# Will this change to a Trainium2 kernel pass its check?

The kernel runs 3 model parts in a row (unet, rnnt, qwen05) on the 8 cores of one Trainium2 chip. It is written with Tile and Bass and kept as a source tree under src/, which a build step joins into one file. The check builds it, runs it in the instruction-level simulator with the race detector on, and compares the outputs with a reference. The source before the change passes.

## The change

~~~diff
--- /dev/null
+++ b/src/common/weave.py
@@ -0,0 +1,11 @@
+def weave(main, side, pattern):
+    chains = {"m": main, "s": side}
+    for name in pattern.replace(" ", ""):
+        next(chains[name], None)
+    for chain in (main, side):
+        for _ in chain:
+            pass
+def through(chain):
+    for _ in chain:
+        pass
+
--- a/src/qwen/attention.py
+++ b/src/qwen/attention.py
@@ -46,10 +46,12 @@
         for i in range(EACH):
             for g in range(GROUPS):
                 self.scores(i, g)
+            yield
             for g in range(GROUPS):
                 self.turned(i, g)
+            yield
             self.mixed(i)
-        return self.mix
+        yield
 def add_attention(k, l, h, x, mix, name):
     nc, out = k.nc, k.sb(name, [P, TILES, OWN], F32)
     ps = k.ps("qo_ps", [P, TILES, OWN], bank=4)
--- a/src/qwen/feed.py
+++ b/src/qwen/feed.py
@@ -1,4 +1,5 @@
 from src.common.exchange import gather, scatter
+from src.common.matmul import accumulate
 from src.common.norm import over_rows, over_tiles
 from src.common.shapes import ACT, ALU, BF16, CORES, F32, P
 from src.qwen.config import OWN, TILES, TOKENS, UNIT_TILES
@@ -11,39 +12,42 @@
     every = k.sb(f"h_all{h}", [P, CORES, TILES * OWN], BF16)
     gather(k, every[:], out[:].rearrange("p t n -> p (t n)"), "R p f -> S p R f", stream=f"rows_of_{h}")
     return every
-def units(k, l, h, every):
-    nc, hid = k.nc, k.sb(f"hid{h}", [P, len(UNIT_TILES), TOKENS], BF16)
-    rows, first = every[:].rearrange("p r (t n) -> p t r n", t=TILES), None
+def units(k, l, h, every, hid):
+    nc, rows = k.nc, every[:].rearrange("p r (t n) -> p t r n", t=TILES)
     for m, size in enumerate(UNIT_TILES):
         ps = k.ps("unit_ps", [P, 2, CORES, OWN], bank=m % 2)
         for n, name in enumerate(("gate", "up")):
             w = k.stream[f"qwen_{name}{l}"]
-            for t in range(TILES):
-                mm = nc.tensor.matmul(ps[:size, n], lhsT=w[:, t, m * P : m * P + size], rhs=rows[:, t], start=t == 0, stop=t == TILES - 1)
-                first = first or mm
+            mm = accumulate(nc, ps[:size, n], ((w[:, t, m * P : m * P + size], rows[:, t]) for t in range(TILES)))
         gate = k.sb(f"gate{m % 2}", [P, TOKENS], F32)
         flat = ps[:size].rearrange("p n r t -> p n (r t)")
         nc.scalar.activation(out=gate[:size], in_=flat[:, 0], func=ACT.Tanh, scale=0.5)
         nc.vector.scalar_tensor_tensor(out=gate[:size], in0=gate[:size], scalar=1.0, in1=flat[:, 0], op0=ALU.add, op1=ALU.mult)
         nc.vector.tensor_tensor(out=hid[:size, m, :], in0=gate[:size], in1=flat[:, 1], op=ALU.mult)
-    return hid, first
-def add_units(k, l, h, x, hid, name):
+        if m == 0:
+            k.stream.window(f"units{l}{h}", mm)
+        yield
+def shares(k, l, h, hid):
     nc, w = k.nc, k.stream[f"qwen_down{l}"]
     part = k.sb(f"part{h}", [P, CORES, TILES * OWN], BF16)
-    by_tile, first = part[:].rearrange("p r (t n) -> p t r n", t=TILES), None
-    for m in range(TILES):
-        ps = k.ps("wd_ps", [P, CORES, OWN], bank=2 + m % 2)
-        for t, size in enumerate(UNIT_TILES):
-            mm = nc.tensor.matmul(ps[:], lhsT=w[:size, t, m * P : (m + 1) * P], rhs=hid[:size, t].rearrange("p (r n) -> p r n", r=CORES),
-                                  start=t == 0, stop=t == len(UNIT_TILES) - 1)
-            first = first or mm
-        (nc.scalar.copy if m % 2 else nc.vector.tensor_copy)(by_tile[:, m], ps[:])
+    by_tile = part[:].rearrange("p r (t n) -> p t r n", t=TILES)
+    for a in range(0, TILES, 2):
+        b = min(a + 2, TILES)
+        ps = k.ps("wd_ps", [P, 2, CORES, OWN], bank=2 + a // 2 % 2)
+        for m in range(a, b):
+            accumulate(nc, ps[:, m - a], ((w[:size, t, m * P : (m + 1) * P], hid[:size, t].rearrange("p (r n) -> p r n", r=CORES))
+                                          for t, size in enumerate(UNIT_TILES)))
+        (nc.scalar.copy if a // 2 % 2 else nc.vector.tensor_copy)(by_tile[:, a:b], ps[:, : b - a])
+        if b < TILES:
+            yield
     parts = k.sb(f"parts{h}", [P, CORES, TILES * OWN], BF16)
     scatter(k, parts[:], part[:], "R p S f -> S p R f", stream=f"parts{h}")
-    tot = k.ps("tot_ps", [P, TILES * OWN], bank=6)
-    for r in range(CORES):
-        nc.tensor.matmul(tot[:], lhsT=k.consts.half[:], rhs=parts[:, r, :], start=r == 0, stop=r == CORES - 1)
+    yield
+    return parts
+def add_shares(k, h, x, parts, name):
+    nc, tot = k.nc, k.ps("tot_ps", [P, TILES * OWN], bank=6)
+    accumulate(nc, tot[:], ((k.consts.half[:], parts[:, r, :]) for r in range(CORES)))
     out = k.sb(name, [P, TILES, OWN], F32)
     nc.vector.tensor_tensor(out=out[:], in0=tot[:].rearrange("p (t n) -> p t n", t=TILES), in1=x[:], op=ALU.add)
-    return out, first
+    return out
 
--- a/src/qwen/layer.py
+++ b/src/qwen/layer.py
@@ -1,12 +1,14 @@
 from src.qwen import load
 from src.qwen.attention import Attention, add_attention, value_tiles
-from src.qwen.config import HALVES, LAYERS
-from src.qwen.feed import add_units, spread_rows, units
+from src.common.shapes import BF16, P
+from src.qwen.config import HALVES, LAYERS, TOKENS, UNIT_TILES
+from src.qwen.feed import add_shares, shares, spread_rows, units
 from src.qwen.project import project_half
 from src.qwen.rows import first_rows, result
 class Qwen:
     def __init__(self, k, pid):
-        self.k, self.x, self.queries, self.every, self.tables = k, [None] * HALVES, {}, {}, load.Tables(k, pid)
+        self.k, self.x, self.queries, self.every, self.sent, self.parts = k, [None] * HALVES, {}, {}, {}, {}
+        self.tables = load.Tables(k, pid)
         self.keys, self.values = ([[None] * HALVES for _ in range(LAYERS)] for _ in range(2))
     def prepare(self):
         self.tables.prepare(self.k)
@@ -20,15 +22,17 @@
         self.keys[l][h], self.values[l][h], first = every, *value_tiles(k, h, every)
         k.stream.window(f"keys{l}{h}", first)
         attention = Attention(k, h, q, self.keys[l][: h + 1], self.values[l][: h + 1], self.tables)
-        self.x[h] = add_attention(k, l, h, self.x[h], attention.run(), f"q_xb{h}")
-        self.last_act = attention.last
-        self.rows = spread_rows(k, l, h, self.x[h], self.vec)
-        return self.rows
-    def feed(self, l, h, rows):
-        hid, first = units(self.k, l, h, rows)
-        self.k.stream.window(f"units{l}{h}", first)
-        self.x[h], first = add_units(self.k, l, h, self.x[h], hid, f"q_xa{h}")
-        self.k.stream.window(f"down{l}{h}", first)
-    def end(self, h):
-        result(self.k, h, self.x[h])
+        yield from attention.run()
+        self.x[h] = add_attention(k, l, h, self.x[h], attention.mix, f"q_xb{h}")
+        yield
+        self.sent[h] = spread_rows(k, l, h, self.x[h], self.vec)
+        yield
+    def feed(self, l, h):
+        hid = self.k.sb(f"hid{h}", [P, len(UNIT_TILES), TOKENS], BF16)
+        yield from units(self.k, l, h, self.sent[h], hid)
+        self.parts[h] = yield from shares(self.k, l, h, hid)
+    def settle(self, h):
+        self.x[h] = add_shares(self.k, h, self.x[h], self.parts[h], f"q_xa{h}")
+    def result(self, h):
+        return result(self.k, h, self.x[h])
 
--- a/src/qwen/rows.py
+++ b/src/qwen/rows.py
@@ -11,6 +11,5 @@
     k.nc.vector.tensor_copy(y2[:], x[:])
     rows = Rows(k, 2, h, OWN, CH)
     rows.turn(y2)
-    rows.send()
-    rows.store(k.nc.sync)
+    return rows
 
--- a/src/rnnt/layer.py
+++ b/src/rnnt/layer.py
@@ -6,7 +6,7 @@
 from src.rnnt.steps import Recurrence, biases, drive, first_state
 class Rnnt:
     def __init__(self, k, pid):
-        self.k, self.rows, self.vec_rows, self.b_in, self.first = k, [], load.vectors(k), load.gate_bias(k), load.first_state(k, pid)
+        self.k, self.rows, self.y1, self.vec_rows, self.b_in, self.first = k, [], {}, load.vectors(k), load.gate_bias(k), load.first_state(k, pid)
     def prepare(self):
         self.vec = columns(self.k, "rnnt_vec", self.vec_rows, bank=7)
         self.state, self.cell = first_state(self.k, self.first)
@@ -19,7 +19,9 @@
         self.recurrence.steps(first, last)
     def finish(self, h):
         x = add_states(self.k, h, self.x, self.trail, self.vec)
-        y1, rows = mlp(self.k, h, x, layer_norm(self.k, x, self.vec), self.vec)
+        yield
+        normed = yield from layer_norm(self.k, x, self.vec)
+        yield
+        self.y1[h], rows = yield from mlp(self.k, h, x, normed, self.vec)
         self.rows.append(rows)
-        return y1
 
--- a/src/rnnt/mlp.py
+++ b/src/rnnt/mlp.py
@@ -17,6 +17,7 @@
     nc.vector.tensor_copy(xb[:], x[:])
     tot = column_sums(k, "ln_ps", xb, bank=6)
     nc.vector.scalar_tensor_tensor(out=c[:], in0=over_tiles(tot[:], TILES), scalar=-1.0 / CH, in1=x[:], op0=ALU.mult, op1=ALU.add)
+    yield
     sq = k.sb("r_sq", [P, TILES, HALF], BF16)
     nc.scalar.activation(out=sq[:], in_=c[:], func=ACT.Square)
     var = column_sums(k, "ln_ps", sq, bank=6)
@@ -24,6 +25,7 @@
     nc.vector.tensor_scalar(out=v[:], in0=var[:], scalar1=1.0 / CH, scalar2=EPS, op0=ALU.mult, op1=ALU.add)
     nc.gpsimd.tensor_tensor(out=c[:], in0=c[:], in1=over_rows(vec["g_m"], HALF), op=ALU.mult)
     rsqrt(nc, y[:], v[:], t[:])
+    yield
     nc.vector.tensor_tensor(out=c[:], in0=c[:], in1=over_tiles(y[:], TILES), op=ALU.mult)
     h = k.sb("r_h", [P, TILES, HALF], BF16)
     nc.vector.tensor_tensor(out=h[:], in0=c[:], in1=over_rows(vec["b_m"], HALF), op=ALU.add)
@@ -37,6 +39,7 @@
         part, bias = hid[:, a * half : (a + 1) * half, :], vec["b_mup"][:, a * half : (a + 1) * half]
         nc.vector.tensor_tensor(out=part, in0=ps[:], in1=over_rows(bias, HALF), op=ALU.add)
         nc.vector.tensor_scalar(out=part, in0=part, scalar1=0.0, scalar2=None, op0=ALU.max)
+    yield
     nc.gpsimd.tensor_tensor(out=x[:], in0=x[:], in1=over_rows(vec["b_mdown"], HALF), op=ALU.add)
     ps = k.ps("down_ps", [P, TILES, HALF], bank=7)
     for m in range(TILES):
--- a/src/schedule.py
+++ b/src/schedule.py
@@ -1,6 +1,7 @@
 from src.common.consts import Consts
 from src.common.order import by_hand
 from src.common.stream import Stream
+from src.common.weave import through, weave
 from src.qwen.layer import Qwen
 from src.qwen.load import loads as qwen_loads
 from src.rnnt.layer import Rnnt
@@ -23,26 +24,36 @@
         y0, rows0 = unet.run()
         rnnt.begin(y0)
         rnnt.steps(0, 2)
+        rows0.turn(y0)
         rows0.send()
-        qwen.begin(A, rnnt.finish(A))
+        through(rnnt.finish(A))
+        qwen.begin(A, rnnt.y1[A])
         qwen.project(0, A)
         rnnt.steps(2, 4)
-    sent_a = qwen.attend(0, A)
-    qwen.begin(B, rnnt.finish(B))
-    qwen.project(0, B)
-    sent_b = qwen.attend(0, B)
-    qwen.feed(0, A, sent_a)
-    qwen.project(1, A)
-    sent_a = qwen.attend(1, A)
-    qwen.feed(0, B, sent_b)
-    for rows in rnnt.rows:
-        rows.send()
-    qwen.project(1, B)
-    sent_b = qwen.attend(1, B)
-    qwen.feed(1, A, sent_a)
-    qwen.end(A)
-    for rows in (rows0, *rnnt.rows):
-        rows.store(k.nc.scalar, qwen.last_act)
-    qwen.feed(1, B, sent_b)
-    qwen.end(B)
+        weave(qwen.attend(0, A), rnnt.finish(B), "ms ms ms ms mmm")
+        qwen.begin(B, rnnt.y1[B])
+        qwen.project(0, B)
+        rows0.store(k.nc.sync)
+        weave(qwen.feed(0, A), qwen.attend(0, B), "mmm s m s m s m s m s")
+        for rows in rnnt.rows:
+            rows.send()
+        qwen.settle(A)
+        qwen.project(1, A)
+        weave(qwen.feed(0, B), qwen.attend(1, A), "mm s m s m s m s m s m s")
+        for rows in rnnt.rows:
+            rows.store(k.nc.sync)
+        qwen.settle(B)
+        qwen.project(1, B)
+        weave(qwen.feed(1, A), qwen.attend(1, B), "mmm s m s m s m s m s")
+        qwen.settle(A)
+        ends = [qwen.result(A)]
+        chain = qwen.feed(1, B)
+        next(chain)
+        ends[0].send()
+        through(chain)
+        ends[0].store(k.nc.sync)
+        qwen.settle(B)
+        ends.append(qwen.result(B))
+        ends[1].send()
+        ends[1].store(k.nc.scalar)
 
--- a/src/unet/output.py
+++ b/src/unet/output.py
@@ -9,7 +9,5 @@
         project(nc, ps[:], k.stream["unet_o"], m, mix)
         nc.vector.scalar_tensor_tensor(out=y0[:, m, :], in0=ps[:], scalar=vec["b_o"][:, m : m + 1], in1=x2[:, m, :],
                                        op0=ALU.add, op1=ALU.add)
-    rows = Rows(k, 0, "", OWN, CH)
-    rows.turn(y0)
-    return y0, rows
+    return y0, Rows(k, 0, "", OWN, CH)
 
~~~

## Review

The diff moves the units window into feed.py, where units passes what accumulate returns for the up product of m == 0 instead of the first matmul, and the down windows disappear. Which lines of src/ define window, name its keys, and place tiles or banks for them?

~~~text
$ grep -rnE 'window|by_hand|last_act|bank=' src
src/qwen/layer.py:21:        k.stream.window(f"keys{l}{h}", first)
src/qwen/layer.py:24:        self.last_act = attention.last
src/qwen/layer.py:29:        self.k.stream.window(f"units{l}{h}", first)
src/qwen/layer.py:31:        self.k.stream.window(f"down{l}{h}", first)
src/qwen/feed.py:9:    factor = row_factor(k, h, x, bank=5)
src/qwen/feed.py:18:        ps = k.ps("unit_ps", [P, 2, CORES, OWN], bank=m % 2)
src/qwen/feed.py:35:        ps = k.ps("wd_ps", [P, CORES, OWN], bank=2 + m % 2)
src/qwen/feed.py:43:    tot = k.ps("tot_ps", [P, TILES * OWN], bank=6)
src/qwen/project.py:23:    ps = k.ps("kv_ps", [P, 2, OWN], bank=5)
src/qwen/project.py:30:    rot_ps = k.ps("krot_ps", [P, 1, OWN], bank=6)
src/qwen/project.py:42:    nc, ps = k.nc, k.ps("q_ps", [P, TILES, OWN], bank=7)
src/qwen/project.py:47:    rot_ps = k.ps("qrot_ps", [P, PER, OWN], bank=6)
src/qwen/project.py:54:    factor = row_factor(k, h, x, bank=7)
src/qwen/attention.py:6:    nc, ps = k.nc, k.ps("vt_ps", [P, EACH, P], bank=6, dtype=BF16)
src/qwen/attention.py:21:        w, ps = h * EACH + i, k.ps("qs_ps", [ROWS, WINDOWS, CORES, RUN], bank=4 + g)
src/qwen/attention.py:33:        turn(k, self.p.pop((i, g)), self.h * EACH + i + 1, k.ps("qpt_ps", [P, WINDOWS, ROWS], bank=6, dtype=BF16), self.pt[i, g],
src/qwen/attention.py:37:        ps, pair = k.ps("qmix_ps", [ROWS, GROUPS, D], bank=7), k.sb(f"q_pair{self.h}", [ROWS, GROUPS, D], BF16)
src/qwen/attention.py:42:        back = k.ps("qback_ps", [P, ROWS], bank=7, dtype=BF16)
src/qwen/attention.py:55:    ps = k.ps("qo_ps", [P, TILES, OWN], bank=4)
src/qwen/load.py:29:    ps = k.ps("trig_ps", [P, 2, own], bank=6, dtype=BF16)
src/qwen/load.py:58:        self.vec, self.trig, self.rot = columns(k, "qwen_vec", self.vec_rows, bank=7), trig(k, self.trig_rows), rotation(k)
src/schedule.py:2:from src.common.order import by_hand
src/schedule.py:10:from src.windows import WINDOWS
src/schedule.py:15:    with by_hand(k):
src/schedule.py:45:        rows.store(k.nc.scalar, qwen.last_act)
src/common/norm.py:12:    ps = k.ps(name, [P, rows], bank=bank)
src/common/warm.py:7:    ps = k.ps("warm_ps", [P, 4, P], bank=BANK, dtype=F32)
src/common/output.py:7:    def turn(self, y, bank=7):
src/common/output.py:10:        ps = k.ps("out_ps", [self.own, tiles, P], bank=bank, dtype=BF16)
src/common/stream.py:23:    def __init__(self, k, loads, windows):
src/common/stream.py:25:        self.loads, self.windows = {load.name: load for load in loads}, dict(windows)
src/common/stream.py:27:    def window(self, name, gate=None):
src/common/stream.py:28:        for load in self.windows.pop(name, "").split():
src/common/order.py:9:    if other is not None and not k.by_hand:
src/common/order.py:12:def by_hand(k):
src/common/order.py:15:        k.by_hand = True
src/common/order.py:17:        k.by_hand = False
src/common/vectors.py:20:    ps = k.ps("vec_ps", [P, P], bank=bank, dtype=BF16)
src/common/groupnorm.py:16:        ps = k.ps("groups_ps", [P, 3, P], bank=j % 4)
src/common/groupnorm.py:34:    ps = k.ps("gn_ps", [P, tiles, CORES, 2, 2], bank=bank)
(68 lines in all)
~~~

window is defined at src/common/stream.py:27 and pops names from src/windows; banks are listed, 40 of 68 lines. Removed down windows may leave loads never started, and the units gate comes later. How does the stream start, place and order loads?

~~~text
$ cat -n src/common/stream.py | sed -n '1,60p'
1	from src.common.arena import RING, lay
2	from src.common.order import behind
3	from src.common.shapes import BF16, P
4	SEMS = 12
5	def wide(n, tiles):
6	    return n * tiles * 2
7	FIRST = [(f"{c}_{tap}", wide(640, 5)) for c in ("c1", "c2") for tap in range(3)] + [("unet_" + n, wide(640, 5)) for n in "kvqo"]
8	FIRST += [("rnnt_in", wide(2560, 5)), ("rnnt_back", wide(2560, 5)), ("rnnt_o", wide(640, 5)), ("rnnt_mup", wide(1280, 5)), ("rnnt_mdown", wide(640, 10))]
9	FIRST += [(f"qwen_{n}{l}", wide(128, 7)) for l in range(2) for n in "kv"]
10	SECOND = [(f"qwen_{n}{l}", wide(c, t)) for l in range(2) for n, c, t in (("q", 896, 7), ("o", 896, 7), ("gate", 608, 7), ("up", 608, 7), ("down", 896, 5))]
11	PLACES = lay(*RING, FIRST) | lay(*RING, SECOND)
12	class Load:
13	    def __init__(self, name, tiles, n, pieces):
14	        self.name, self.tiles, self.n, self.pieces = name, tiles, n, pieces
15	def matrix(name, w):
16	    (rows, n), pieces = w.shape, []
17	    full, rest = divmod(rows, P)
18	    pieces.append(((slice(0, P), slice(0, full)), w[: full * P, :].rearrange("(t p) n -> p t n", p=P)))
19	    if rest:
20	        pieces.append(((slice(0, rest), slice(full, full + 1)), w[full * P :, :].rearrange("(t p) n -> p t n", t=1)))
21	    return Load(name, full + (rest > 0), n, pieces)
22	class Stream:
23	    def __init__(self, k, loads, windows):
24	        self.k, self.tiles, self.count = k, {}, 0
25	        self.loads, self.windows = {load.name: load for load in loads}, dict(windows)
26	        self.sems = [k.tc.alloc_semaphore(f"stream_{n}") for n in range(SEMS)]
27	    def window(self, name, gate=None):
28	        for load in self.windows.pop(name, "").split():
29	            self._send(self.loads[load], gate)
30	    def _send(self, load, gate):
31	        k, tc = self.k, self.k.tc
32	        w = self.tiles[load.name] = k.sb("w_" + load.name, [P, load.tiles, load.n], BF16, at=PLACES[load.name])
33	        sem = self.sems[self.count % SEMS]
34	        self.count += 1
35	        with tc.tile_critical(name="load_" + load.name, done={(sem, 16 * len(load.pieces)): [w]}):
36	            behind(k, tc.active_crit_inst, gate)
37	            for index, src in load.pieces:
38	                k.nc.sync.dma_start(out=w[index], in_=src).then_inc(sem, 16)
39	    def __getitem__(self, name):
40	        return self.tiles[name]
~~~

stream.py:27-38 shows that window drops an unknown key silently, that a load starts only when its key is called, that 12 semaphores rotate by count, and that the gate goes to behind. schedule.py:10 imports WINDOWS from src/windows. Which key starts each load, and does any load sit under the removed down keys?

~~~text
$ grep -rnE '"|WINDOWS' src/windows.py
1:WINDOWS = {
2:    "start": "c1_0 c1_1",
3:    "norm1": "c1_2 c2_0 c2_1",
4:    "norm2": "c2_2 unet_k unet_v",
5:    "norm3": "unet_q",
6:    "values": "rnnt_in unet_o rnnt_back rnnt_o rnnt_mup rnnt_mdown qwen_k0 qwen_v0 qwen_q0 qwen_o0",
7:    "keys00": "qwen_gate0 qwen_up0 qwen_down0",
8:    "units00": "qwen_k1 qwen_v1 qwen_q1 qwen_o1",
9:    "keys10": "qwen_gate1 qwen_up1 qwen_down1",
~~~

windows.py shows no load under a down key, but units00 starts qwen_k1, qwen_v1, qwen_q1 and qwen_o1. Hazard one: feed(0, A) now runs before attend(0, B) has used qwen_o0, so a new load may share its bytes. stream.py:1 names arena: what are RING and lay, and what else is placed?

~~~text
$ cat -n src/common/arena.py | sed -n '1,70p'
1	from src.common.shapes import F32, P, nbytes
2	RING = 0, 154368
3	KEEP = 154368, 158528
4	ACTS = 158528, 212480
5	BANK = 2048
6	def lay(start, end, items):
7	    out, at = {}, start
8	    for name, size in items:
9	        out[name], at = at, at + (size + 31) // 32 * 32
10	    assert at <= end, f"plan needs {at - end} bytes more"
11	    return out
12	class Arena:
13	    def __init__(self, sbuf, psum, plan):
14	        self.sbuf, self.psum, self.plan = sbuf, psum, plan
15	    def sb(self, name, shape, dtype=F32, at=None):
16	        at = self.plan[name] if at is None else at
17	        return self.sbuf.tile(list(shape), dtype, name=name, tag=name, offset=at)
18	    def ps(self, name, shape, bank, dtype=F32):
19	        cols = 1
20	        for n in shape[1:]:
21	            cols *= n
22	        assert shape[0] <= P and bank * BANK + cols * nbytes(dtype) <= 8 * BANK, name
23	        return self.psum.tile(list(shape), dtype, name=name, tag=f"{name}{bank}", offset=bank * BANK)
~~~

arena.py and stream.py:7-11 lay SECOND linearly: qwen_o0 ends at 2*12544=25088, qwen_q1 begins at 2*12544+2*8512+8960=51072, so units00 does not meet qwen_o0. Activations without at use self.plan (arena.py:16). Following the names hid, part and parts of the diff, which bytes does src/qwen/plan.py give them and which tiles share them?

~~~text
$ cat -n src/qwen/plan.py | sed -n '1,70p'
1	from src.common.arena import ACTS, lay
2	SHARED = ACTS[0], ACTS[0] + 14976
3	REST = SHARED[1], ACTS[1]
4	ITEMS = []
5	for h in range(2):
6	    ITEMS += [(f"{name}{h}", size) for name, size in (
7	        ("q_xa", 896), ("q_xb", 896), ("q_xg", 896), ("q_sq", 448), ("q_v", 128), ("q_y", 128), ("q_t", 128), ("q_h", 448),
8	        ("kv_t", 256), ("kv_b", 128), ("k_cos", 128), ("k_sin", 128), ("kv_send", 128), ("kv_all", 1024), ("v_keys", 512),
9	        ("q_q", 448), ("q_mix", 448), ("q_pair", 256), ("h_all", 3584), ("hid", 2560), ("qp", 1024), ("qpt", 896), ("qw_max", 32), ("qw_sum", 32), ("gate", 1024), ("rows1", 1280))]
10	ITEMS += [("q_f", 896), ("q_b", 448), ("q_cos", 896), ("q_sin", 896)]
11	PLAN = lay(*SHARED, [(f"{name}{h}", 3584) for h in range(2) for name in ("part", "parts")]) | lay(*REST, ITEMS)
12	for h in range(2):
13	    PLAN[f"q_out{h}"] = PLAN[f"q_h{h}"]
14	    PLAN[f"rows2{h}"] = PLAN[f"h_all{h}"]
15	    PLAN[f"v_flat{h}"] = PLAN[f"q_xg{h}"]
~~~

src/qwen/plan.py gives q_f, q_b, q_cos and q_sin one place each and its other listed names two numbered places, puts rows2 on h_all and q_out on q_h of the same h, and puts part and parts into SHARED. Hazard two: the diff delays rows0.turn(y0) and spreads turn, send and store. From common/output.py (printed by the first grep): which tiles and queues do these three use?

~~~text
$ cat -n src/common/output.py | sed -n '1,50p'
1	from src.common.exchange import gather
2	from src.common.order import queued
3	from src.common.shapes import BF16, CORES, P, RUN
4	class Rows:
5	    def __init__(self, k, n, part, own, ch):
6	        self.k, self.n, self.part, self.own, self.ch, self.name = k, n, part, own, ch, f"rows{n}{part}"
7	    def turn(self, y, bank=7):
8	        k, tiles = self.k, self.ch // P
9	        self.rows = k.sb(self.name, [self.own, self.ch], BF16)
10	        ps = k.ps("out_ps", [self.own, tiles, P], bank=bank, dtype=BF16)
11	        for t in range(tiles):
12	            k.nc.tensor.transpose(ps[:, t, :], y[:, t, :], k.consts.ident[:])
13	        k.nc.vector.tensor_copy(self.rows[:], ps[:].rearrange("p t c -> p (t c)"))
14	    def send(self):
15	        self.every = self.k.nc.dram_tensor(self.name, [self.own // RUN, CORES, RUN, self.ch], BF16)
16	        gather(self.k, self.every[:, :, :, :], self.rows[:], "R (i s) c -> S i R s c", stream="rows", s=RUN)
17	    def store(self, engine, after=None):
18	        first = self.own * CORES * int(self.part or 0)
19	        out = self.k.outs[self.n][first : first + self.own * CORES, :].rearrange("(i r s) c -> i r s c", r=CORES, s=RUN)
20	        dma = engine.dma_start(out=out, in_=self.every[:, :, :, :])
21	        queued(self.k, dma.ins, after)
~~~

output.py:6-21 shows that turn takes tile rows0 and bank 7, reads y0 at its call, and that send goes through gather with stream "rows" to DRAM and store reads that DRAM on the given engine. From import line 1: how do gather and scatter of exchange.py count, wait and order their semaphores?

~~~text
$ cat -n src/common/exchange.py | sed -n '1,70p'
1	from src.common.shapes import CORES
2	ALL = [list(range(CORES))]
3	def gather(k, dst, src, pattern, stream="main", **sizes):
4	    _send(k, dst, src, stream, sizes, repeat=pattern)
5	def scatter(k, dst, src, pattern, stream="main", **sizes):
6	    _send(k, dst, src, stream, sizes, rearrange=pattern)
7	def _send(k, dst, src, stream, sizes, **word):
8	    with k.tc.collective(replica_groups=ALL, shared_outs=[dst], sems=1, stream=stream) as cc:
9	        (recv,) = cc.sems
10	        inc = cc.remote_dma_broadcast_einops(dst, src, remote_sem=recv, sizes=sizes or None, **word)
11	        cc.wait_inc(recv, inc, acquire=[dst])
~~~

exchange.py:7-11 shows one semaphore and one acquire per collective, with the stream passed on; the engine is not shown. Hazard three: finish(B) interleaves with attend(0, A), so rnnt tiles may share bytes with live qwen tiles, and y0 must outlive rnnt.steps(0, 2). Where do the plans of src/ lay these, and which streams are used?

~~~text
$ grep -rnE 'PLAN|lay\(|ITEMS|SHARED|REST|KEEP|EACH =|OWN, |"y0"|"r_|, stream=|"rows|_x[12]"|^ +\("|\), \("' src
src/qwen/config.py:4:EACH = WINDOWS // HALVES
src/qwen/feed.py:4:from src.qwen.config import OWN, TILES, TOKENS, UNIT_TILES
src/qwen/feed.py:12:    gather(k, every[:], out[:].rearrange("p t n -> p (t n)"), "R p f -> S p R f", stream=f"rows_of_{h}")
src/qwen/feed.py:42:    scatter(k, parts[:], part[:], "R p S f -> S p R f", stream=f"parts{h}")
src/qwen/project.py:5:from src.qwen.config import CH, EACH, EPS, OWN, PER, RUN, TILES
src/qwen/project.py:33:    gather(k, every[:], send[:].rearrange("p n t -> p (n t)"), "R p f -> S p R f", stream=f"kv{h}")
src/qwen/rows.py:3:from src.qwen.config import CH, OWN, TILES
src/qwen/rows.py:12:    rows = Rows(k, 2, h, OWN, CH)
src/qwen/plan.py:2:SHARED = ACTS[0], ACTS[0] + 14976
src/qwen/plan.py:3:REST = SHARED[1], ACTS[1]
src/qwen/plan.py:4:ITEMS = []
src/qwen/plan.py:6:    ITEMS += [(f"{name}{h}", size) for name, size in (
src/qwen/plan.py:7:        ("q_xa", 896), ("q_xb", 896), ("q_xg", 896), ("q_sq", 448), ("q_v", 128), ("q_y", 128), ("q_t", 128), ("q_h", 448),
src/qwen/plan.py:8:        ("kv_t", 256), ("kv_b", 128), ("k_cos", 128), ("k_sin", 128), ("kv_send", 128), ("kv_all", 1024), ("v_keys", 512),
src/qwen/plan.py:9:        ("q_q", 448), ("q_mix", 448), ("q_pair", 256), ("h_all", 3584), ("hid", 2560), ("qp", 1024), ("qpt", 896), ("qw_max", 32), ("qw_sum", 32), ("gate", 1024), ("rows1", 1280))]
src/qwen/plan.py:10:ITEMS += [("q_f", 896), ("q_b", 448), ("q_cos", 896), ("q_sin", 896)]
src/qwen/plan.py:11:PLAN = lay(*SHARED, [(f"{name}{h}", 3584) for h in range(2) for name in ("part", "parts")]) | lay(*REST, ITEMS)
src/qwen/plan.py:13:    PLAN[f"q_out{h}"] = PLAN[f"q_h{h}"]
src/qwen/plan.py:14:    PLAN[f"rows2{h}"] = PLAN[f"h_all{h}"]
src/qwen/plan.py:15:    PLAN[f"v_flat{h}"] = PLAN[f"q_xg{h}"]
src/qwen/attention.py:4:from src.qwen.config import EACH, GROUPS, OWN, PER, ROWS, RUN, TILES, WINDOWS
src/main.py:9:PLAN = consts.PLAN | unet_plan.PLAN | rnnt_plan.PLAN | qwen_plan.PLAN
src/main.py:18:        run(Kernel(tc, ins, outs, Arena(sbuf, psum, PLAN)))
src/common/output.py:6:        self.k, self.n, self.part, self.own, self.ch, self.name = k, n, part, own, ch, f"rows{n}{part}"
src/common/output.py:16:        gather(self.k, self.every[:, :, :, :], self.rows[:], "R (i s) c -> S i R s c", stream="rows", s=RUN)
src/common/arena.py:3:KEEP = 154368, 158528
src/common/arena.py:6:def lay(start, end, items):
src/common/stream.py:8:FIRST += [("rnnt_in", wide(2560, 5)), ("rnnt_back", wide(2560, 5)), ("rnnt_o", wide(640, 5)), ("rnnt_mup", wide(1280, 5)), ("rnnt_mdown", wide(640, 10))]
src/common/stream.py:10:SECOND = [(f"qwen_{n}{l}", wide(c, t)) for l in range(2) for n, c, t in (("q", 896, 7), ("o", 896, 7), ("gate", 608, 7), ("up", 608, 7), ("down", 896, 5))]
src/common/stream.py:11:PLACES = lay(*RING, FIRST) | lay(*RING, SECOND)
src/common/consts.py:1:from src.common.arena import KEEP, lay
src/common/consts.py:3:PLAN = lay(*KEEP, [("ident", 256), ("half", 256), ("ones", 256), ("twice", 256), ("b_in", 256), ("warm", 32), ("unet_vec", 272), ("unet_vec_rows", 256), ("rnnt_vec", 256), ("rnnt_vec_rows", 256),
src/common/consts.py:4:                   ("qwen_vec", 256), ("qwen_vec_rows", 256), ("edges", 32), ("rot", 256), ("spread", 224), ("mask", 256), ("trig", 512)])
src/common/exchange.py:3:def gather(k, dst, src, pattern, stream="main", **sizes):
src/common/exchange.py:5:def scatter(k, dst, src, pattern, stream="main", **sizes):
src/common/exchange.py:8:    with k.tc.collective(replica_groups=ALL, shared_outs=[dst], sems=1, stream=stream) as cc:
src/rnnt/layer.py:4:from src.rnnt.config import OWN, TILES
src/rnnt/mlp.py:7:    nc, out, rows = k.nc, k.sb(f"r_x{h}", [P, TILES, HALF], F32), slice(h * HALF, (h + 1) * HALF)
src/rnnt/mlp.py:16:    xb, c = k.sb("r_xb", [P, TILES, HALF], BF16), k.sb("r_c", [P, TILES, HALF], F32)
src/rnnt/mlp.py:20:    sq = k.sb("r_sq", [P, TILES, HALF], BF16)
(75 lines in all)
~~~

main.py:9 joins four plans and mlp.py:7-20 names r_x, r_xb, r_c and r_sq; those lines did not show where r_ tiles, y0 and rows0 lie. Streams kv, rows_of and parts are per h, while "rows" is shared. From main.py:9: which offsets do the rnnt and unet plans give, against REST from 158528+14976=173504?

~~~text
$ grep -rnE '", [0-9]+\)|ACTS|[^ ]PLAN\[|PLAN = |lay\(|y0 = |y0, |import rnnt_plan|= max\(' src
src/qwen/plan.py:1:from src.common.arena import ACTS, lay
src/qwen/plan.py:2:SHARED = ACTS[0], ACTS[0] + 14976
src/qwen/plan.py:3:REST = SHARED[1], ACTS[1]
src/qwen/plan.py:7:        ("q_xa", 896), ("q_xb", 896), ("q_xg", 896), ("q_sq", 448), ("q_v", 128), ("q_y", 128), ("q_t", 128), ("q_h", 448),
src/qwen/plan.py:8:        ("kv_t", 256), ("kv_b", 128), ("k_cos", 128), ("k_sin", 128), ("kv_send", 128), ("kv_all", 1024), ("v_keys", 512),
src/qwen/plan.py:9:        ("q_q", 448), ("q_mix", 448), ("q_pair", 256), ("h_all", 3584), ("hid", 2560), ("qp", 1024), ("qpt", 896), ("qw_max", 32), ("qw_sum", 32), ("gate", 1024), ("rows1", 1280))]
src/qwen/plan.py:10:ITEMS += [("q_f", 896), ("q_b", 448), ("q_cos", 896), ("q_sin", 896)]
src/qwen/plan.py:11:PLAN = lay(*SHARED, [(f"{name}{h}", 3584) for h in range(2) for name in ("part", "parts")]) | lay(*REST, ITEMS)
src/main.py:9:PLAN = consts.PLAN | unet_plan.PLAN | rnnt_plan.PLAN | qwen_plan.PLAN
src/schedule.py:23:        y0, rows0 = unet.run()
src/common/arena.py:4:ACTS = 158528, 212480
src/common/arena.py:6:def lay(start, end, items):
src/common/stream.py:11:PLACES = lay(*RING, FIRST) | lay(*RING, SECOND)
src/common/consts.py:3:PLAN = lay(*KEEP, [("ident", 256), ("half", 256), ("ones", 256), ("twice", 256), ("b_in", 256), ("warm", 32), ("unet_vec", 272), ("unet_vec_rows", 256), ("rnnt_vec", 256), ("rnnt_vec_rows", 256),
src/common/consts.py:4:                   ("qwen_vec", 256), ("qwen_vec_rows", 256), ("edges", 32), ("rot", 256), ("spread", 224), ("mask", 256), ("trig", 512)])
src/common/groupnorm.py:15:        lo, hi = max(j - 1, 0), min(j + 2, tiles)
src/rnnt/layer.py:14:        self.x, self.batches = y0, biases(self.k, self.b_in)
src/rnnt/plan.py:3:FIRST = [("h_init", 160), ("cell", 320), ("hc_rows", 1280), ("y0", 960)]
src/rnnt/plan.py:4:ITEMS = FIRST + [("trail", 640)] + [(f"{n}{b}", size) for b in range(2) for n, size in (("sig", 576), ("tan", 192), ("prod", 192), ("tcell", 192))]
src/rnnt/plan.py:5:ITEMS += [("r_x0", 640), ("r_x1", 640), ("r_xb", 320), ("r_c", 640), ("r_sq", 320), ("r_v", 128), ("r_y", 128), ("r_t", 128), ("r_h", 320), ("r_hid", 640)]
src/rnnt/plan.py:6:ITEMS += [("r_out0", 320), ("r_out1", 320)]
src/rnnt/plan.py:7:PLAN = lay(*SHARED, ITEMS)
src/unet/output.py:6:    nc, y0 = k.nc, k.sb("y0", [P, TILES, OWN], BF16)
src/unet/output.py:14:    return y0, rows
src/unet/plan.py:4:EARLY = [("x_rows", 1280), ("h1", 1200), ("y1", 2160), ("h2", 1080), ("member", 1280), ("gn_sq", 384), ("xT", 1200)]
src/unet/plan.py:6:    ("groups", 3840), ("gn_sums", 64), ("gn_own", 64), ("gn_all", 512), ("gn_tot", 64), ("gn_a", 32), ("gn_b", 32), ("gn_t", 32), ("cbias", 32),
src/unet/plan.py:7:    ("x2", 1920), ("h3", 960), ("k_own", 960), ("v_own", 1280), ("q_own", 960), ("k_all", 7680), ("v_all", 7680),
src/unet/plan.py:8:    ("p0", 1536), ("p1", 1536), ("p2", 1536), ("pt0", 1152), ("pt1", 1152), ("u_max0", 32), ("u_sum0", 32), ("u_max1", 32), ("u_sum1", 32), ("u_max2", 32), ("u_sum2", 32), ("mix", 960), ("pair0", 256), ("pair1", 256), ("rows0", 1280),
src/unet/plan.py:10:PLAN = lay(SHARED[0] + sum(size for _, size in FIRST), SHARED[1], EARLY) | lay(*REST, LATE)
src/build.py:52:            if ours and (n not in self.tree.body or getattr(n, "level", 0)):
~~~

Plans: rnnt/plan.py puts y0 1760 bytes into SHARED and every r_ item inside SHARED, linear, away from REST, so attend(0, A) shares no SBUF bytes with these items of finish(B); both use PSUM banks 5, 6 and 7. rows0 lies in unet REST; its offset stays open. Hazard four: by_hand now spans the rest of the schedule, order.py:9 tests k.by_hand, and stream gates pass through behind (stream.py:36). What do behind and queued drop there?

~~~text
$ cat -n src/common/order.py | sed -n '1,40p'
1	from contextlib import contextmanager
2	from concourse import mybir
3	SYNC = mybir.DependencyInfo(mybir.DependencyClass.Sync, mybir.DependencyReason.DATA)
4	QUEUE = mybir.DependencyInfo(mybir.DependencyClass.NoSync, mybir.DependencyReason.SCHED_ONLY)
5	def behind(k, ins, other):
6	    if other is not None:
7	        k.tc.add_manual_dep(ins, other.ins.name, SYNC, reason="held back")
8	def queued(k, ins, other):
9	    if other is not None and not k.by_hand:
10	        k.tc.add_manual_dep(ins, other.ins.name, QUEUE, reason="queued")
11	@contextmanager
12	def by_hand(k):
13	    e = mybir.EngineType
14	    with k.tc.manual_schedule(engines={e.PE, e.Activation, e.DVE, e.SP}):
15	        k.by_hand = True
16	        yield
17	        k.by_hand = False
~~~

order.py:5-9 shows that behind keeps its Sync gate under by_hand; queued alone is dropped. EACH decides whether attend(0, B) reads kv_all0 before the scatter of feed(0, A), hazard five; accumulate must accept a generator and return the gate matmul. From feed.py and attention.py in the diff: what do these definitions and constants say?

~~~text
$ grep -rnE 'accumulate|pairs|last = |return (mm|last|inst)|tensor\.matmul|^(WINDOWS|HALVES|OWN|TOKENS|UNIT_TILES|TILES|RUN|GROUPS|EACH|PER|ROWS|CH)\b.* = |^LATE|^ +\("(?:x|c|k)|keys\[|kv_all|"q_f"|"q_b"|"q_cos"' src
src/qwen/config.py:1:CH, TILES, LAYERS = 896, 7, 2
src/qwen/config.py:2:GROUPS, PER = 2, 7
src/qwen/config.py:3:RUN, WINDOWS, HALVES = 16, 4, 2
src/qwen/config.py:4:EACH = WINDOWS // HALVES
src/qwen/config.py:5:OWN = EACH * RUN
src/qwen/config.py:6:TOKENS = OWN * 8
src/qwen/config.py:7:ROWS = PER * RUN
src/qwen/config.py:9:UNIT_TILES = (128, 128, 128, 128, 96)
src/qwen/layer.py:20:        self.keys[l][h], self.values[l][h], first = every, *value_tiles(k, h, every)
src/qwen/layer.py:22:        attention = Attention(k, h, q, self.keys[l][: h + 1], self.values[l][: h + 1], self.tables)
src/qwen/feed.py:22:                mm = nc.tensor.matmul(ps[:size, n], lhsT=w[:, t, m * P : m * P + size], rhs=rows[:, t], start=t == 0, stop=t == TILES - 1)
src/qwen/feed.py:37:            mm = nc.tensor.matmul(ps[:], lhsT=w[:size, t, m * P : (m + 1) * P], rhs=hid[:size, t].rearrange("p (r n) -> p r n", r=CORES),
src/qwen/feed.py:45:        nc.tensor.matmul(tot[:], lhsT=k.consts.half[:], rhs=parts[:, r, :], start=r == 0, stop=r == CORES - 1)
src/qwen/project.py:17:    nc.tensor.matmul(ps, lhsT=rot, rhs=x, start=True, stop=True)
src/qwen/project.py:32:    every = k.sb(f"kv_all{h}", [P, CORES, 2 * OWN], BF16)
src/qwen/project.py:36:    f, lo, hi = k.sb("q_f", [P, PER, OWN], F32), slice(0, D), slice(D, P)
src/qwen/project.py:45:    f, b, q = pair_heads(k, ps, factor), k.sb("q_b", [P, PER, OWN], BF16), k.sb(f"q_q{h}", [P, EACH, PER, RUN], BF16)
src/qwen/project.py:48:    rotate(k, ("q_cos", "q_sin"), b[:], trig[:, 2:4], rot, rot_ps[:], q[:].rearrange("p i m s -> p m i s"),
src/qwen/plan.py:8:        ("kv_t", 256), ("kv_b", 128), ("k_cos", 128), ("k_sin", 128), ("kv_send", 128), ("kv_all", 1024), ("v_keys", 512),
src/qwen/plan.py:10:ITEMS += [("q_f", 896), ("q_b", 448), ("q_cos", 896), ("q_sin", 896)]
src/qwen/attention.py:1:from src.common.matmul import accumulate, project
src/qwen/attention.py:25:            nc.tensor.matmul(ps[:, b * EACH : b * EACH + n], lhsT=heads, rhs=self.keys[b][part, :n], start=b == 0, stop=False, skip_group_check=True)
src/qwen/attention.py:26:        nc.tensor.matmul(ps[:, w], lhsT=self.spread, rhs=self.mask, start=False, stop=True, skip_group_check=True)
src/qwen/attention.py:39:            accumulate(k.nc, ps[:, g, :], ((self.pt[i, g][:, j, :], self.values[j // EACH][:, j % EACH, g * D : g * D + D]) for j in range(w + 1)))
src/qwen/attention.py:44:        self.last = k.nc.scalar.copy(self.mix[:, :, i * RUN : (i + 1) * RUN], back[:].rearrange("p (m s) -> p m s", m=PER))
src/windows.py:1:WINDOWS = {
src/common/norm.py:14:        k.nc.tensor.matmul(ps[:], lhsT=k.consts.ones[:], rhs=x[:, t, :], start=t == 0, stop=t == tiles - 1)
src/common/warm.py:10:        mm = k.nc.tensor.matmul(ps[:], lhsT=k.consts.ident[:], rhs=rhs, start=True, stop=True)
src/common/matmul.py:1:def accumulate(nc, out, pairs, last=False):
src/common/matmul.py:2:    pairs = list(pairs)
src/common/matmul.py:3:    all_of_them = [nc.tensor.matmul(out, lhsT=lhsT, rhs=rhs, start=n == 0, stop=n == len(pairs) - 1) for n, (lhsT, rhs) in enumerate(pairs)]
src/common/matmul.py:6:    return accumulate(nc, out, ((w[:, t, m * 128 : m * 128 + size], act[:, t]) for t in range(w.shape[1])))
src/common/groupnorm.py:18:        nc.tensor.matmul(part, lhsT=member[:, j * P : (j + 1) * P], rhs=member[:, lo * P : hi * P], start=True, stop=True)
src/common/groupnorm.py:28:    last = nc.vector.tensor_tensor(out=own[:, 1, :, :tiles], in0=sums[:], in1=own[:, 0, :, :tiles], op=ALU.subtract)
src/common/groupnorm.py:39:            mm = nc.tensor.matmul(ps[:, j], lhsT=groups[:, i, j - i + 1, :], rhs=every[:, :, :, :, i], start=i == near[0], stop=i == near[-1])
src/common/shapes.py:4:RUN = 16
src/rnnt/config.py:1:CH, TILES, STEPS, RUN = 640, 5, 4, 16
src/rnnt/config.py:2:OWN = STEPS * RUN
src/rnnt/steps.py:28:                k.nc.tensor.matmul(out, lhsT=b_in[:], rhs=pick, start=pair == 0, stop=False, skip_group_check=True)
src/rnnt/steps.py:39:                    k.nc.tensor.matmul(ps[:, j, slot * OWN : (slot + 1) * OWN], lhsT=block(k, "in", t, slot, u), rhs=x2[:, t, :],
(56 lines in all)
~~~

config.py:3-4 gives EACH=4//2=2, and matmul.py:2-3 lists the generator; its return line was not shown, nor unet/plan.py:5. With EACH=2 attend reads keys by its third step. Hazard six, from exchange.py:8-11: when collectives of one stream follow each other, how does Tile keep their semaphores and shared destinations apart?

~~~text
$ grep -rnE 'shared_outs|wait_inc|stream=|same stream|per stream|each stream|collective\(' docs
(library or docs, not printed)
~~~

The docs grep pointed to 02-tile.md:87, which asks that the signal permitting other cores to write a tile name that tile, through release= (with nc.gpsimd.remote_sem_update, synchronizes= serves too) or the collective's shared_outs, and 02-tile.md:329, which wants a wait_inc traced later than the core's own sends that it counts and earlier than the next collective with equal replica_groups and stream, or with that semaphore; exchange.py:8-11 passes shared_outs and traces the wait right after the send. The handshake code and unet/plan.py:5 stayed unread, so their hazards stay partly open. Does the changed kernel pass the check?

## Verdict

1. The change extends by_hand over the whole schedule, interleaves attend with finish or feed, delays rows0.turn and moves sends and stores.
2. Weights: stream.py:7-11 lays SECOND linearly. qwen_o0 ends at 25088 and qwen_q1 begins at 51072, so starting units00 before attend(0, B) does not overwrite qwen_o0. windows.py prints no load under a down key. The load order is unchanged, and order.py:5-7 keeps the Sync gate; only queued is dropped.
3. Activations: rnnt/plan.py:3-7 puts r_ tiles and y0 in SHARED, linearly; attend's activation tiles lie in REST; part and parts of feed lie in SHARED, and feed follows finish(B).
4. kv_all0: EACH is 2 (config.py:3-4), so attend(0, B) traces its reads of keys before the last shares and the scatter of feed(0, A). A peer's next project(1, A) needs those parts, which orders its write after the reads.
5. PSUM: the steps of feed use banks 0 to 3, settle bank 6, attention 4 to 7; the double wd_ps takes 2*8*32*4=2048 bytes, exactly one bank. The steps that were read consume their bank before yielding.
6. Collectives: exchange.py:8-11 passes shared_outs and traces wait_inc at once, as 02-tile.md:87 and 329 want. The handshake code stayed unread: partly open.
7. The offset of rows0 in REST is partly open (unet/plan.py:5 unread), but its send still precedes begin(A).
8. The heaviest risk, peers overwriting kv_all0 or SHARED early, likely comes out ordered.

Forecast: passes.

## The check

~~~text
tile_stack_unet_rnnt_qwen05.py: 42 modules, 1201 lines
Relative error of output 0 in the simulator: 2.865e-03
Relative error of output 1 in the simulator: 3.731e-03
Relative error of output 2 in the simulator: 4.201e-03
1 passed
~~~

## What the pass rests on

The changed kernel passed, outputs within 4.3e-3. plan.py gives hid0 of feed(0, A) and q_mix1 of attend(0, B) separate bytes, and the two chains are now interleaved; that buffer choice may be what the weave rests on. In attention.py, printed by the earlier greps, which tiles does attend take before its first yield and which engine writes and reads q_mix?

~~~text
$ cat -n src/qwen/attention.py | sed -n '1,66p'
1	from src.common.matmul import accumulate, project
2	from src.common.shapes import ALU, BF16, CORES, D, F32, P
3	from src.common.softmax import divided, exponents, turn
4	from src.qwen.config import EACH, GROUPS, OWN, PER, ROWS, RUN, TILES, WINDOWS
5	def value_tiles(k, h, every):
6	    nc, ps = k.nc, k.ps("vt_ps", [P, EACH, P], bank=6, dtype=BF16)
7	    flat, out = k.sb(f"v_flat{h}", [P, EACH, CORES, RUN], BF16), k.sb(f"v_keys{h}", [P, EACH, P], BF16)
8	    first = nc.gpsimd.tensor_copy(flat[:], every[:, :, 1, :].rearrange("p r (i s) -> p i r s", i=EACH))
9	    for i in range(EACH):
10	        nc.tensor.transpose(ps[:, i, :], flat[:, i].rearrange("p r s -> p (r s)"), k.consts.ident[:])
11	    nc.vector.tensor_copy(out[:], ps[:])
12	    return out, first
13	class Attention:
14	    def __init__(self, k, h, q, keys, values, tables):
15	        self.k, self.h, self.q, self.values = k, h, q, values
16	        self.keys = [every[:, :, 0, :].rearrange("p r (i s) -> p i r s", s=RUN) for every in keys]
17	        self.spread, self.mask = tables.spread[:].rearrange("s m t -> s (m t)"), tables.mask[:].rearrange("s (r t) -> s r t", r=CORES)
18	        self.mix, self.p, self.tot, self.pt = k.sb(f"q_mix{h}", [P, PER, OWN], BF16), {}, {}, {}
19	    def scores(self, i, g):
20	        k, nc, h, part = self.k, self.k.nc, self.h, slice(g * D, g * D + D)
21	        w, ps = h * EACH + i, k.ps("qs_ps", [ROWS, WINDOWS, CORES, RUN], bank=4 + g)
22	        heads = self.q[part, i].rearrange("p m s -> p (m s)")
23	        for b in range(h + 1):
24	            n = EACH if b < h else i + 1
25	            nc.tensor.matmul(ps[:, b * EACH : b * EACH + n], lhsT=heads, rhs=self.keys[b][part, :n], start=b == 0, stop=False, skip_group_check=True)
26	        nc.tensor.matmul(ps[:, w], lhsT=self.spread, rhs=self.mask, start=False, stop=True, skip_group_check=True)
27	        self.p[i, g] = k.sb(f"qp{g}", [ROWS, WINDOWS * P], BF16)
28	        self.tot[i, g] = exponents(k, "qw", ps[:, : w + 1].rearrange("q i r s -> q (i r s)"), self.p[i, g][:, : (w + 1) * P], g)
29	    def turned(self, i, g):
30	        k = self.k
31	        k.nc.vector.reciprocal(out=self.tot[i, g][:], in_=self.tot[i, g][:])
32	        self.pt[i, g] = k.sb(f"qpt{g}", [P, WINDOWS, ROWS], BF16)
33	        turn(k, self.p.pop((i, g)), self.h * EACH + i + 1, k.ps("qpt_ps", [P, WINDOWS, ROWS], bank=6, dtype=BF16), self.pt[i, g],
34	             k.nc.vector.tensor_copy if g else k.nc.scalar.copy)
35	    def mixed(self, i):
36	        k, w = self.k, self.h * EACH + i
37	        ps, pair = k.ps("qmix_ps", [ROWS, GROUPS, D], bank=7), k.sb(f"q_pair{self.h}", [ROWS, GROUPS, D], BF16)
38	        for g in range(GROUPS):
39	            accumulate(k.nc, ps[:, g, :], ((self.pt[i, g][:, j, :], self.values[j // EACH][:, j % EACH, g * D : g * D + D]) for j in range(w + 1)))
40	        for g in range(GROUPS):
41	            divided(k, pair[:, g, :], ps[:, g, :], self.tot[i, g][:])
42	        back = k.ps("qback_ps", [P, ROWS], bank=7, dtype=BF16)
43	        k.nc.tensor.transpose(back[:], pair[:].rearrange("q g d -> q (g d)"), k.consts.ident[:ROWS, :ROWS])
44	        self.last = k.nc.scalar.copy(self.mix[:, :, i * RUN : (i + 1) * RUN], back[:].rearrange("p (m s) -> p m s", m=PER))
45	    def run(self):
46	        for i in range(EACH):
47	            for g in range(GROUPS):
48	                self.scores(i, g)
49	            yield
50	            for g in range(GROUPS):
51	                self.turned(i, g)
52	            yield
53	            self.mixed(i)
54	        yield
55	def add_attention(k, l, h, x, mix, name):
56	    nc, out = k.nc, k.sb(name, [P, TILES, OWN], F32)
57	    ps = k.ps("qo_ps", [P, TILES, OWN], bank=4)
58	    for m in range(TILES):
59	        project(nc, ps[:, m, :], k.stream[f"qwen_o{l}"], m, mix)
60	    nc.vector.tensor_tensor(out=out[:], in0=ps[:], in1=x[:], op=ALU.add)
61	    return out
~~~

The plan of src/ allows two tiles to share bytes, as rows2 does on h_all, so Tile must order a new tile behind users of the old one. Which lines of the Tile page say when a tile's bytes are released and what happens when the older tile is used after a newer one was taken?

~~~text
$ grep -rnE 'slot|overlap|offset=' docs/trainium-docs/programming-models/02-tile.md
(library or docs, not printed)
~~~

attention.py:18-44 shows that attend takes q_mix at its start, first writes it with scalar.copy in mixed, and holds PSUM banks 4 to 7. 02-tile.md:48 and 206, pointed to by the page grep, say that with tiles placed by offset= the first write of a tile is held until tiles written before it on those bytes are used for the last time, and that under manual_schedule the compile stops when the pool slot wanted by one instruction would be freed by nothing but a later instruction of its own engine. Does sharing q_mix1 with hid0 do so?

src/qwen/plan.py gives q_mix1 of attend and hid0 of feed separate bytes, which lets feed(0, A) and attend(0, B) interleave. With q_mix1 on hid0, the scalar.copy of mixed(0), attend's third step, must wait for the last shares matmul that reads hid0, traced later. That matmul stands on PE behind the transpose of mixed(1), whose bank 7 needs the same copy to have read bank 7. Under by_hand neither engine can reorder, so Tile's scheduler should find a deadlock at the build. Before the change, attend(0, B) ended before feed(0, A), so sharing was likely harmless.

~~~diff
--- a/src/qwen/plan.py
+++ b/src/qwen/plan.py
@@ -13,4 +13,5 @@
     PLAN[f"q_out{h}"] = PLAN[f"q_h{h}"]
     PLAN[f"rows2{h}"] = PLAN[f"h_all{h}"]
     PLAN[f"v_flat{h}"] = PLAN[f"q_xg{h}"]
+PLAN["q_mix1"] = PLAN["hid0"]
 
~~~

Likely a deadlock at the build: Tile's scheduler should stop with an Activation copy in mixed (attention.py:44) waiting for q_mix1's bytes, held by hid0, and PE instructions stuck behind it; the simulator should not start.

~~~text
tile_stack_unet_rnnt_qwen05.py: 42 modules, 1202 lines
E   concourse.bass_interp.DeadlockException: Deadlock detected!
E   Tile q_mix1_2741 (needed by I-2824, InstTensorCopy from src/qwen/attention.py:44) is waiting for a slot of tag 'q_mix1' (without tag= or offset=, a tile's tag is its name) of pool 'arena' (bufs=1); live tiles on the bytes of that tag's free slots: hid0_2655.
E   If tiles on the same bytes must be live at the same time, give one of them other bytes, for example with offset= or a larger ring window.
Core 0 deadlocked waiting for tile slot q_mix1_2741 (space=SB, bytes=57344, tag=Some("q_mix1_arena_95")) in I-2824
(cores stuck: [0]; every core's waits and its program are in check.log)
1 failed
~~~

## Why

The changed kernel passed, its largest relative error 4.201e-03. In src/schedule.py the pattern for feed(0, A) and attend(0, B) puts attend's third step, with the q_mix1 copy of mixed(0), after five feed steps; the shares matmuls that read hid0 come from the sixth on. src/qwen/plan.py gives the two tiles separate bytes. With q_mix1 placed on hid0, Tile's scheduler stopped the build: the copy at src/qwen/attention.py:44 waited for bytes on which hid0 was live. The messages do not show the PE side of the cycle. This run bears out that one buffer choice under the woven order; the stream gates, the collectives, rows0 and kv_all0 were not isolated.

Here hid0 and q_mix1 on separate bytes held before and after the change, and sharing them in the woven version deadlocked at the build.

Read before the verdict: src/common/stream.py:1-60, src/common/arena.py:1-70, src/qwen/plan.py:1-70, src/common/output.py:1-50, src/common/exchange.py:1-70, src/common/order.py:1-40.
